# Will this change to a Trainium2 kernel pass its check?

The kernel runs 3 model parts in a row (gemma, jetmoe, whisper) on the 8 cores of one Trainium2 chip. It is written with Tile and Bass and kept as a source tree under src/, which a build step joins into one file. The check builds it, runs it in the instruction-level simulator with the race detector on, and compares the outputs with a reference. The source before the change passes.

## The change

~~~diff
--- a/src/common/exchange.py
+++ b/src/common/exchange.py
@@ -1,7 +1,7 @@
 from concourse.kernels.custom_comms import collective
 from src.common.hw import ALL, ALU, N_CORES, POOL
 from src.common.topology import arms, increments_to_root
-RING = 34
+RING = 40
 def open_exchange(k, outs, sends, lanes, stream, patient=True):
     program = k.program
     n = sends + lanes if program.exchanges else RING
@@ -120,6 +120,9 @@
     assert rows.shape[0] * N_CORES == x.shape[0]
     exchange.gather_rows(x[:, cols], rows)
 def hand_over_blocks(exchange, x, rows):
-    i, blocks = x.shape[0] // N_CORES, x.rearrange("p (c f) -> p c f", f=rows.shape[1])
-    exchange.everyone(blocks, rows, "R (c i) f -> S (R i) c f", sizes=dict(i=i))
+    i, width = x.shape[0] // N_CORES, rows.shape[1]
+    whole, rest = divmod(x.shape[1], width)
+    blocks = x[:, 0 : whole * width].rearrange("p (c f) -> p c f", f=width)
+    exchange.everyone(blocks, rows[0 : whole * i], "R (c i) f -> S (R i) c f", sizes=dict(i=i))
+    exchange.gather_rows(x[:, whole * width :], rows[whole * i : (whole + 1) * i, 0:rest])
 
--- a/src/gemma/body.py
+++ b/src/gemma/body.py
@@ -85,7 +85,7 @@
 def output(k, between):
     k.output_tiles()
     make_gain(k)
-    k.ex_out = open_exchange(k, [k.x1_own, *k.got, *k.next], 1 + sum(map(len, SENT)) + NT, 4, "c")
+    k.ex_out = open_exchange(k, [k.x1_own, *k.got, *k.next], 1 + sum(map(len, SENT)) + 2 * NT, 4, "c")
     send_x1(k)
     ends = [finish(k, t) for t in range(NT)]
     for t in range(NT):
--- a/src/gemma/config.py
+++ b/src/gemma/config.py
@@ -6,6 +6,7 @@
 HD = 256
 COLS = D // N_CORES
 OWN = T // NT // N_CORES
+NEXT = 2048
 FF = 9216
 FC = FF // N_CORES
 NG = 3
--- a/src/gemma/layer.py
+++ b/src/gemma/layer.py
@@ -1,7 +1,7 @@
 from src.common.hw import ALU, AX, BF16, DVE, F32, N_CORES, P
 from src.common.products import take
 from src.common.program import Layer
-from src.gemma.config import COLS, D, FC, GROUP, HD, KD, NG, NT, OWN, T
+from src.gemma.config import COLS, D, FC, GROUP, HD, KD, NEXT, NG, NT, OWN, T
 from src.gemma.plan import BANKS, REGIONS
 class Gemma(Layer):
     def __init__(self, program, out):
@@ -91,7 +91,7 @@
         self.got = [tile(f"got{t}", f"got{t}", [P, N_CORES, COLS]) for t in range(NT)]
         self.parts = [tile("parts", f"part{h}", [P, D // 2]) for h in range(2)]
         self.y2, self.pair = tile("sums", "y2", [P, COLS], F32), tile("pair", "pair", [P, 2, COLS], F32)
-        self.next = [tile("next", f"next{t}", [P, D]) for t in range(NT)]
+        self.next = [tile("next", f"next{t}", [P, NEXT]) for t in range(NT)]
         self.rows_out = [tile("rows", f"row_out{t}", [P, COLS]) for t in range(NT)]
         token = tile("rows", "token", [P, OWN], F32)
         self.nc.vector.tensor_reduce(
--- a/src/gemma/plan.py
+++ b/src/gemma/plan.py
@@ -14,7 +14,7 @@
     w1=area("H1"),
     w2=area("H2"),
     **{f"w_down{q}": area("D0 D1 D2", 10368 * q, 10368) for q in range(4)},
-    x1_own=area("D2", 15872, 2304),
+    x1_own=area("D2", 13824, 2304),
     hid=area("E", 0, 6912),
     hid_last=area("D3", 16384, 1536),
     hid_end=area("E", SLOT, 768),
@@ -23,7 +23,7 @@
     **{f"got{t}": area("F G", at, 4608) for t, at in enumerate((18432, 9216, 4608, 0))},
     parts=area("F G", 13824, 4608),
     own=area("D0 D1", 16384, 4608),
-    next=area("H2", 4736, 18432),
+    next=area("H2", 2304, 16384),
 )
 BANKS = dict(
     xT=(0, 1, 6), rot=7, k=2, v=3, q=(4, 5), scores=6, pT=1, mix=7,
--- a/src/jetmoe/body.py
+++ b/src/jetmoe/body.py
@@ -5,7 +5,7 @@
 from src.common.sync import section
 from src.jetmoe.combine import finish_sums, hand_on, send_rows, start_sums
 from src.jetmoe.config import (
-    AHEAD, BATCHES, BRANCH_AT, COMPLETE, DOWN, E, HALVES, HIDDEN, LAST, N_GROUPS, N_PIECES, SEND_BEHIND, SENDS, SHARED_AT, SUMS_AT, TB,
+    AHEAD, BATCHES, COMPLETE, DOWN, E, HALVES, HIDDEN, LAST, N_GROUPS, N_PIECES, SEND_BEHIND, SENDS, SHARED_AT, SUMS_AT, TB,
 )
 from src.jetmoe.dispatch import (
     evacuate_gathered, evacuate_half, evacuate_tile, gather_tile, norm_scales, slot_scales_prepare, sum_squares,
@@ -51,8 +51,8 @@
     k.ex_hidden = open_exchange(k, [k.hs_all, *landings], sends, 1, "b", patient=False)
 def connect(k, following):
     k.received_tiles(following)
-    k.remote = [k.s_recv, *k.y_recv, k.following]
-    k.ex = open_exchange(k, k.remote, SENDS, 1, "a", patient=False)
+    remote = [k.s_recv, *k.y_recv, k.following]
+    k.ex = open_exchange(k, remote, SENDS, 1, "a", patient=False)
 def shared_expert(k):
     play(k, "load_slots", STAGES)
 def gate_up_section(k, p):
@@ -105,7 +105,7 @@
     with section(k.tc, f"pieces{first}") as done:
         reached = take_pieces(k, p, done, first, end)
         p.settle(lambda: add_nothing(k))
-        done(*reached, k.hid, *(k.bank[b] for b in LAST_BANKS))
+        done(*reached, k.hid, k.c.zeros, *(k.bank[b] for b in LAST_BANKS))
 def last_section(k, p):
     with section(k.tc, "last") as done:
         take_pieces(k, p, done, SUMS_AT, len(DOWN))
@@ -121,11 +121,6 @@
         k.hidden += shared_gather_send(k, 2)
         k.ex_hidden.to_root(k.beside, everyone=True)
         load_window_starts(k)
-        k.ex_hidden.settle()
-        k.ex.meet(*k.remote)
-        k.free("sg")
-        overflow_check(k)
-        k.ring.feed("ring_end", range(BRANCH_AT, len(k.ring.pieces)))
     for arrival in k.hidden:
         k.ex_hidden.arrive(arrival)
     down_start_section(k, p)
@@ -138,10 +133,14 @@
 def down_and_sums(k, between):
     p = k.p
     shared_rows_exchange(k)
+    k.ex_hidden.settle()
     p.down.spent = p.spent
     rows_section(k, p)
     k.own_tiles()
     k.rows = {i: send_rows(k, i) for i in AHEAD}
+    k.free("slot0", "slot1", "slot2", "last")
+    k.ex.settle()
+    overflow_check(k)
     for i in AHEAD:
         for g in BATCHES[i]:
             start_sums(k, g)
@@ -150,6 +149,7 @@
         finish_batch(k, i)
         hand_on(k, i)
     k.handed = k.copied
+    k.last_rows_tile()
     last_section(k, p)
     k.free(*(f"slot{i}" for i in range(k.ring.n)))
     k.finished_tiles()
--- a/src/jetmoe/config.py
+++ b/src/jetmoe/config.py
@@ -20,8 +20,7 @@
 N_PIECES = ND * F // PIECE
 BLOCKS_PER_PIECE = PIECE // P
 RING = 14
-BRANCH_AT = 30
-SHARED_AT = 6
+SHARED_AT = 3
 BANKWISE = 3
 GROUPS = ((0, 6), (6, 4), (10, 3), (13, 3))
 N_GROUPS = len(GROUPS)
--- a/src/jetmoe/layer.py
+++ b/src/jetmoe/layer.py
@@ -3,7 +3,7 @@
 from src.common.ring import Ring
 from src.common.sync import Signals
 from src.jetmoe.config import (
-    BATCHES, CAP, D, DSL, FSJ, FSL, HIDDEN, IN_SBUF, LAST, ND, NF, N_GROUPS, OWN, PIECE, RING, T, TB, TURNS, batch_width,
+    AHEAD, BATCHES, CAP, D, DSL, FSJ, FSL, HIDDEN, IN_SBUF, LAST, ND, NF, N_GROUPS, OWN, PIECE, RING, T, TB, TURNS, batch_width,
 )
 from src.jetmoe.loads import weight_pieces
 from src.jetmoe.plan import BANKS, REGIONS
@@ -11,6 +11,7 @@
     def __init__(self, program, out, x_rows):
         super().__init__(program, "jetmoe", out, REGIONS, BANKS)
         self.x, self.x_rows, self.x_own = None, x_rows, None
+        self.ws = {}
         self.resume = None
         self.beside = []
         self.p = Pipeline(self)
@@ -24,7 +25,6 @@
         self.xT = [self.tile("xT", f"xT{i}", [P, ND, P]) for i in range(2)]
         self.bank = self.map.hold(range(N_BANKS), [P, 512])
         self.ssq, self.rstd = self.small("ssq", [P, TB], F32), self.small("rstd", [P, TB], F32)
-        self.products = []
         self.sg_s = self.small("sg_s", [P, FSL], F32)
         self.hs = [self.tile(region, f"hs{b}", [P, TURNS, 2, 16]) for b, region in enumerate(("small", "small", "more"))]
     def hidden_tiles(self):
@@ -56,9 +56,12 @@
         self.sg = self.tile("sg", "sg", [P, NF, CAP], F32)
         self.hid = self.tile("hid", "hid", [P, NF, CAP])
     def row_tiles(self):
-        self.free("slot10", "slot13", "hsT")
+        self.free("slot10", "hsT", "hT")
         self.yw = self.tile("yw", "yw", [P, ND, 2, N_CORES, 16])
-        self.y_send = [self.batch_tile("y_send", i) for i in range(len(BATCHES))]
+        self.y_send = [self.batch_tile("y_send", i) for i in AHEAD]
+    def last_rows_tile(self):
+        self.free("slot13")
+        self.y_send.append(self.batch_tile("y_send", LAST))
     def batch_tile(self, name, i):
         return self.tile(name + "_last" * (i == LAST), f"{name}{i}", [P, 2, batch_width(i)])
 class Pipeline(Signals):
--- a/src/jetmoe/loads.py
+++ b/src/jetmoe/loads.py
@@ -15,13 +15,11 @@
 def load_shared_down(k):
     k.wsd = k.small("wsd", [P, FSJ, DSL])
     k.stream.section("moe_wsd", [load(k.wsd, runs(k.ins["w_sd"][:, :]))])
-def load_shared(k):
-    k.ws, half = k.tile("ws", "ws", [P, 2, ND, FSL]), ND // 2
-    ws = [
-        (k.ws[:, n, ts(h, half)], runs(k.ins[name][:, :])[:, ts(h, half)])
-        for n, name in enumerate(("w_sg", "w_su")) for h in range(2)
-    ]
-    k.stream.section("moe_shared", [Load([k.ws], ws)])
+def load_shared(k, h):
+    half = ND // 2
+    ws = k.ws[h] = k.tile(("ws_first", "ws")[h], f"ws{h}", [P, 2, half, FSL])
+    pieces = [(ws[:, n], runs(k.ins[name][:, :])[:, ts(h, half)]) for n, name in enumerate(("w_sg", "w_su"))]
+    k.stream.section(f"moe_shared{h}", [Load([ws], pieces)])
 def weight_pieces(ins):
     pieces = []
     for name in ("w_gate", "w_up"):
--- a/src/jetmoe/overflow.py
+++ b/src/jetmoe/overflow.py
@@ -6,7 +6,7 @@
 from src.common.vectors import feature_blocks
 from src.jetmoe.config import CAP, D, E, EPS, ND, NF, ROWS, T, TB, WIN
 N = N_CORES + 1
-CHUNK = 32
+CHUNK = 64
 def overflow_limits(k):
     pool = k.nc.gpsimd
     k.groups = k.small("groups", [P, N])
@@ -48,8 +48,8 @@
     def tile(name, shape, dtype=BF16):
         return k.tile("dense", "dense_" + name, shape, dtype)[:]
     return dict(
-        x=tile("x", [P, N_CORES * k.x_rows.shape[1]]), w=tile("w", [P, ND, P]), wd=tile("wd", [P, NF, CHUNK]),
-        sg=tile("sg", [P, P], F32), rows=tile("rows", [P, CHUNK], F32), gates=tile("gates", [P, E]),
+        x=tile("x", [P, N_CORES * k.x_rows.shape[1]]), h=tile("h", [P, ND, P]), w=tile("w", [P, ND, P]),
+        wd=tile("wd", [P, NF, CHUNK]), sg=tile("sg", [P, P], F32), rows=tile("rows", [P, CHUNK], F32), gates=tile("gates", [P, E]),
         mine=tile("mine", [P, E], F32), **{name: tile(name, [P, 1], F32) for name in ("weight", "ssq", "eps", "std", "rstd")},
     )
 def normalize(k, s, t0):
@@ -61,7 +61,7 @@
     dma(out=s["gates"], in_=k.ins["gates"][bass.ds(t0, P), :])
     combine(nc, s["mine"], s["gates"], k.is_mine[:], ALU.mult)
     dve.tensor_reduce(s["weight"], s["mine"], AX, ALU.add)
-    square_sum(nc, x, s["ssq"], k.hT[:].rearrange("p j s -> p (j s)")[:, 0:D])
+    square_sum(nc, x, s["ssq"], s["h"].rearrange("p j s -> p (j s)"))
     dve.memset(s["eps"], EPS)
     rsqrt_by_root(nc, s["rstd"], s["ssq"], D, s["eps"], s["std"])
     dve.tensor_scalar(x, x, s["rstd"], None, ALU.mult)
@@ -69,14 +69,14 @@
     for j in range(ND):
         tb = k.bank[j % 2][:].bitcast(BF16)[:, 0:P]
         nc.tensor.transpose(tb, blocks[:, j, :], k.c.ident[:])
-        dve.tensor_scalar(k.hT[:, j, 0:P], tb, k.gT[:, j : j + 1], None, ALU.mult)
+        dve.tensor_scalar(s["h"][:, j, :], tb, k.gT[:, j : j + 1], None, ALU.mult)
 def hidden_block(k, s, f):
     nc = k.nc
     for m, name in enumerate(("w_gate", "w_up")):
         v = k.ins[name][:, :, :].rearrange("o (p j) f -> p (o j) f", p=P)
         nc.sync.dma_start(out=s["w"], in_=v[:, :, bass.ds(f * P, P)])
         ps = k.bank[2 * m + 2][:, 0:P]
-        accumulate(nc, ps, [(s["w"][:, j, :], k.hT[:, j, 0:P]) for j in range(ND)])
+        accumulate(nc, ps, [(s["w"][:, j, :], s["h"][:, j, :]) for j in range(ND)])
         if m == 0:
             nc.scalar.activation(s["sg"], ps, AF.Silu)
         else:
--- a/src/jetmoe/plan.py
+++ b/src/jetmoe/plan.py
@@ -3,10 +3,11 @@
 REGIONS = dict(
     gates=area("A", 4416, 160),
     small=area("H1", 0, 2 * SLOT),
-    ws=area("D2", 4608, 11264),
+    ws=area("D2", SLOT, 5632),
+    ws_first=area("H2", 18688, 5632),
     hT=area("D0 D1", 20992, 5376),
     last=area("C", 2 * SLOT, 1088),
-    more=area("H2", 4096, 640),
+    more=area("C", 17536, 448),
     xT=area("D0 D1", 26368, 8192),
     hsT=area("F", 13824, 4608),
     hsT_last=area("D0 D1", 34560, 1536),
@@ -22,7 +23,7 @@
     sg=area("H2", 4736, 14784),
     hid=area("D0 D1", 26368, 7392),
     yw=area("D2", SLOT, SLOT),
-    y_send=area("F G", 13920, 5120),
+    y_send=area("D0 D1", 20992, 5120),
     y_send_last=area("F G", 24576, 3072),
     slot0=area("H1", 2 * SLOT, SLOT),
     slot1=area("C", 0, SLOT),
@@ -38,7 +39,7 @@
     slot11=area("E", 0, SLOT),
     slot12=area("D0", SLOT, SLOT),
     slot13=area("G", 0, SLOT),
-    dense=area("H2", 4736, 11648),
+    dense=area("C"),
 )
 BANKS = dict(route=6, weigh=7)
 DOWN_BANKS = ((0, 3), (3, 3), (6, 2), (8, 2), (10, 3), (13, 3))
--- a/src/jetmoe/shared.py
+++ b/src/jetmoe/shared.py
@@ -5,7 +5,9 @@
     return k.bank[(0, 7)[b % 2]]
 def shared_products(k, b):
     out = shared_bank(k, b)[:, 0 : 2 * FSL].rearrange("p (n f) -> p n f", n=2)
-    k.products.append(accumulate(k.nc, out, [(k.xT[b % 2][:, j, :], k.ws[:, :, j, :]) for j in range(ND)]))
+    half = ND // 2
+    pairs = [(k.xT[b % 2][:, j, :], k.ws[j // half][:, :, j % half, :]) for j in range(ND)]
+    accumulate(k.nc, out, pairs)
 def shared_activate(k, b, p=None):
     nc, bank = k.nc, shared_bank(k, b)
     rs = k.rstd[:, b : b + 1]
--- a/src/schedule.py
+++ b/src/schedule.py
@@ -6,7 +6,7 @@
 from src.gemma.layer import Gemma
 from src.jetmoe import body as jetmoe_body
 from src.jetmoe.combine import collect, store as store_moe
-from src.jetmoe.config import AHEAD, BRANCH_AT, D as MOE_WIDTH, LAST, TB
+from src.jetmoe.config import AHEAD, LAST, TB
 from src.jetmoe.dispatch import spare_columns
 from src.jetmoe.layer import Jetmoe
 from src.jetmoe.loads import load_gates, load_shared, load_shared_down
@@ -26,20 +26,20 @@
         gemma_body.projection_and_norm(gemma)
         gemma_body.first_units(gemma)
         load_gates(moe)
-        load_shared(moe)
+        load_shared(moe, 1)
         feed(moe, range(4, 9))
         routing = route(moe)
         gemma_body.other_units(gemma, beside_units(moe, routing))
         gemma_body.output(gemma, beside_output(gemma, moe, routing))
         jetmoe_body.last_tile(moe)
         gemma.ex_out.settle()
-        gemma.free("late", "rows", "sums", "pair", "x1_own")
+        gemma.free("late", "rows", "sums", "pair", "x1_own", "next")
         jetmoe_body.connect(moe, [P, TEXT_WIDTH])
         jetmoe_body.shared_expert(moe)
-        moe.free("ws")
+        moe.free("ws", "ws_first", "more")
+        feed(moe, (10,), [10, *range(moe.ring.n, moe.ring.n + 2)])
         keep_own(gemma)
-        feed(moe, (9, 10), [9, 10, *range(moe.ring.n, BRANCH_AT)])
-        gemma.free("next")
+        moe.ring.feed("ring_end", range(moe.ring.n + 2, len(moe.ring.pieces)))
         moe.routed_tiles()
     jetmoe_body.routed_expert(moe)
     text = Whisper(program, program.outs[2], moe.following[0:TEXT_TOKENS, :])
@@ -68,10 +68,11 @@
     return between
 def beside_output(gemma, moe, routing):
     def resume():
-        feed(moe, (11, 12), after=gemma.ex_out.release(gemma.rows_out[NT - 1]))
+        feed(moe, (9, 11, 12), after=gemma.ex_out.release(gemma.rows_out[NT - 1]))
     moe.resume = resume
     def between(t):
         if t == 0:
+            load_shared(moe, 0)
             feed(moe, (1, 2))
             run(routing, 1)
         elif t == 1:
@@ -82,7 +83,7 @@
             gemma.free("hid")
             gemma.own_tile()
             feed(moe, (3,), after=gemma.ex_out.release(gemma.parts[1]), parts=BESIDE)
-            moe.x = [tile[:, 0:MOE_WIDTH] for tile in gemma.next]
+            moe.x = gemma.next
             moe.x_own = gemma.own
             moe.input_tiles()
             gemma.spare = spare_columns(moe)
~~~

## Review

The diff moves several regions in src/jetmoe/plan.py (ws, more, y_send, dense), adds ws_first and frees tiles in a new order. This look asks which byte ranges the moved regions share with the other MoE regions, slots included, before the change.

~~~text
$ cat -n src/jetmoe/plan.py | sed -n '1,60p'
1	from src.common.arena import SLOT, area
2	from src.common.hw import ACT, DVE
3	REGIONS = dict(
4	    gates=area("A", 4416, 160),
5	    small=area("H1", 0, 2 * SLOT),
6	    ws=area("D2", 4608, 11264),
7	    hT=area("D0 D1", 20992, 5376),
8	    last=area("C", 2 * SLOT, 1088),
9	    more=area("H2", 4096, 640),
10	    xT=area("D0 D1", 26368, 8192),
11	    hsT=area("F", 13824, 4608),
12	    hsT_last=area("D0 D1", 34560, 1536),
13	    s_send=area("D2", 2 * SLOT, 2048),
14	    hs_all=area("F", 0, 11264),
15	    next=area("F", 11264, 2560),
16	    s_recv=area("H2", 0, 4096),
17	    y_recv=area("A B", 0, 5120),
18	    y_recv_last=area("A B", 5120, 3072),
19	    near=area("E", 0, 8704),
20	    own=area("H2", 19520, 2560),
21	    own_last=area("H2", 22720, 1536),
22	    sg=area("H2", 4736, 14784),
23	    hid=area("D0 D1", 26368, 7392),
24	    yw=area("D2", SLOT, SLOT),
25	    y_send=area("F G", 13920, 5120),
26	    y_send_last=area("F G", 24576, 3072),
27	    slot0=area("H1", 2 * SLOT, SLOT),
28	    slot1=area("C", 0, SLOT),
29	    slot2=area("C", SLOT, SLOT),
30	    slot3=area("D0", 0, SLOT),
31	    slot4=area("D3", 0, SLOT),
32	    slot5=area("D3", SLOT, SLOT),
33	    slot6=area("H0", 0, SLOT),
34	    slot7=area("H0", SLOT, SLOT),
35	    slot8=area("H0", 2 * SLOT, SLOT),
36	    slot9=area("D2", 0, SLOT),
37	    slot10=area("D2", SLOT, SLOT),
38	    slot11=area("E", 0, SLOT),
39	    slot12=area("D0", SLOT, SLOT),
40	    slot13=area("G", 0, SLOT),
41	    dense=area("H2", 4736, 11648),
42	)
43	BANKS = dict(route=6, weigh=7)
44	DOWN_BANKS = ((0, 3), (3, 3), (6, 2), (8, 2), (10, 3), (13, 3))
45	CUT_BANKS = ({DVE: 0, ACT: 1}, {DVE: 2, ACT: 3}, {DVE: 4}, {ACT: 5})
46	TURN_BANKS = ((6, 7), (0, 1), (2, 3), (4, 5))
47	SUM_BANKS = ({DVE: 2, ACT: 3}, {DVE: 6, ACT: 7}, {ACT: 0}, {ACT: 1})
48	LAST_BANKS = (4, 5)
49	LATE_BANKS = (0, 1)
50	LATE, KEPT = ("own", "small", "y_recv_last", "y_send_last"), ("near", "next", "own_last")
~~~

The diff reorders free, settle and overflow_check in src/jetmoe/body.py. This look asks what order the routed expert follows there, from the slot stages on.

~~~text
$ cat -n src/jetmoe/body.py | sed -n '20,99p'
20	    shared_activate, shared_down_bank, shared_down_products, shared_gather_send, shared_products, shared_rows_exchange,
21	    shared_turn, take_shared_rows,
22	)
23	def preload(k, function):
24	    k.nc.scalar.preload_act_table(dict(silu=AF.Silu)[function])
25	STAGES = dict(
26	    preload=preload, resume=lambda k: k.resume(), squares=sum_squares, transpose=transpose_tile, gather=gather_tile, take=evacuate_tile, half=evacuate_half,
27	    norms=norm_scales, prepare_scales=slot_scales_prepare, gathered=evacuate_gathered,
28	    products=shared_products, activate=shared_activate, turn=shared_turn, load_slots=load_slots_in_use,
29	)
30	def early_tiles(k, step):
31	    order = (
32	        "squares:0 transpose:0 gather:0 take:0",
33	        "transpose:1 gather:1 half:1:0:act half:1:1:dve squares:1 preload:silu",
34	        "products:0",
35	        """norms:0:2 products:1 activate:0 activate:1 resume squares:2 transpose:2 gather:2 take:2 norms:2:3 turn:0
36	        products:2 activate:2 turn:1""",
37	    )
38	    play(k, order[step], STAGES)
39	    if step == TB - 1:
40	        k.hidden = shared_gather_send(k, 0)
41	def last_tile(k):
42	    order = """
43	        squares:3 transpose:3 gather:3 half:3:0:dve norms:3:4 half:3:1:dve turn:2 products:3 gathered prepare_scales
44	    """
45	    play(k, order, STAGES)
46	    k.hidden += shared_gather_send(k, 1)
47	def connect_hidden(k):
48	    k.hidden_tiles()
49	    landings = [tile for _, _, landing in k.beside for tile in landing]
50	    sends = len(HALVES) * len(HIDDEN) + len(k.beside)
51	    k.ex_hidden = open_exchange(k, [k.hs_all, *landings], sends, 1, "b", patient=False)
52	def connect(k, following):
53	    k.received_tiles(following)
54	    k.remote = [k.s_recv, *k.y_recv, k.following]
55	    k.ex = open_exchange(k, k.remote, SENDS, 1, "a", patient=False)
56	def shared_expert(k):
57	    play(k, "load_slots", STAGES)
58	def gate_up_section(k, p):
59	    nc = k.nc
60	    with section(k.tc, "gate_up") as done:
61	        k.shape_reg = nc.tensor.shape_register(0)
62	        nc.tensor.move_shape([k.shape_reg], [[(1, k.n_slots)]])
63	        shared_activate(k, TB - 1, p)
64	        gate_projection(k, p)
65	        activate_gate(k, p)
66	        up_projection(k, p)
67	        multiply_up(k, p)
68	        used = [k.hsT[-1], k.hs_last, k.sg_last, k.rstd, k.c.ident, k.rs_wide, k.pick, k.slot_rstd]
69	        done(p.tile3, 4, *used, k.hid, *k.bank, *k.ring.read())
70	        done(p.upped, N_BANKS, k.sg, k.hT)
71	def down_start_section(k, p):
72	    with section(k.tc, "down_start") as done:
73	        p.down = Reader(k.ring, k.nc.tensor, p, 2 * N_PIECES, len(DOWN), P)
74	        down_pieces(k, p, range(SHARED_AT))
75	        k.nc.tensor.wait_ge(p.upped, N_BANKS)
76	        for b in range(TB):
77	            shared_down_products(k, p, b)
78	        take_shared_rows(k, p)
79	        done(p.sent, TB, k.s_send, k.hs_all, k.wsd, *(shared_down_bank(k, b) for b in range(2)))
80	        summing = [k.bank[b] for b, (first, _) in enumerate(DOWN_BANKS) if first < DOWN[0][3]]
81	        done(p.summed, TB, k.hid, *summing, *k.ring.read())
82	def take_pieces(k, p, done, first, end):
83	    last = [n for n in range(first, end) if not k.ring.has_later(2 * N_PIECES + n)]
84	    for count, n in enumerate(last):
85	        done(p.spent, count + 1, k.ring.slots[(2 * N_PIECES + n) % k.ring.n])
86	    down_pieces(k, p, range(first, end))
87	    return p.spent, len(last)
88	def cut_and_copy(k, p, groups):
89	    for which in (DVE, ACT):
90	        for g in groups:
91	            cut_windows(k, p, g, which)
92	        for g in groups:
93	            copy_rows(k, p, g, which)
94	def rows_section(k, p):
95	    with section(k.tc, "rows") as done:
96	        take_pieces(k, p, done, SHARED_AT, COMPLETE[0] + 2)
97	        turn_windows(k, p, 0)
98	        turn_windows(k, p, 1)
99	        cut_and_copy(k, p, [g for i in AHEAD for g in BATCHES[i]])
~~~

Lines 71-96 of src/jetmoe/body.py showed SHARED_AT splitting the down pieces between two sections, with ring.has_later and ring.read deciding the releases. Ring feeds also change in src/schedule.py. How does src/common/ring.py place pieces in slots and which waits guard a refill?

~~~text
$ cat -n src/common/ring.py | sed -n '1,80p'
1	from math import prod
2	from typing import NamedTuple
3	from src.common.hw import ts
4	from src.common.sync import section
5	class Piece(NamedTuple):
6	    src: object
7	    shape: tuple
8	class Ring:
9	    def __init__(self, program, n, pieces):
10	        self.tc, self.nc, sems = program.tc, program.nc, program.sems
11	        self.fed, self.freed, self.issued = sems.ring("fed", n), sems.get("freed"), sems.get("issued")
12	        self.n, self.pieces, self.slots = n, list(pieces), {}
13	        self.parts = [1] * len(self.pieces)
14	        self.used = {}
15	    def feed(self, name, numbers, after=None, parts=1):
16	        sync = self.nc.sync
17	        with section(self.tc, name, after) as done:
18	            done(self.issued, 1, *(self.slots[slot] for slot in sorted({i % self.n for i in numbers})))
19	            sync.sem_inc(self.issued, 1)
20	            for i in numbers:
21	                if i >= self.n:
22	                    sync.wait_ge(self.freed, i - self.n + 1)
23	                src, shape = self.pieces[i]
24	                dst, self.parts[i], width = self._place(i, shape), parts, shape[-1] // parts
25	                for n in range(parts):
26	                    at = (slice(None),) * len(shape) + (ts(n, width),)
27	                    sync.dma_start(out=dst[at], in_=src[at]).then_inc(self.fed[i % self.n], 16)
28	    def _place(self, i, shape):
29	        dst = self.slots[i % self.n][:, 0 : prod(shape)]
30	        return dst.rearrange("p (a d) -> p a d", a=shape[0]) if len(shape) == 2 else dst
31	    def wait(self, engine, i):
32	        engine.wait_ge(self.fed[i % self.n], 16 * sum(self.parts[i % self.n : i + 1 : self.n]))
33	    def piece(self, i):
34	        self.used[i % self.n] = self.slots[i % self.n]
35	        return self.slots[i % self.n]
36	    def read(self):
37	        used, self.used = list(self.used.values()), {}
38	        return used
39	    def has_later(self, i):
40	        return i + self.n < len(self.pieces)
41	    def last_pieces(self):
42	        return [i for i in range(len(self.pieces)) if not self.has_later(i)]
43	class Sums:
44	    def __init__(self, banks, spans, width, stride):
45	        self.banks, self.spans, self.width, self.stride = banks, spans, width, stride
46	    def find(self, n):
47	        return next((b, n - first) for b, (first, count) in enumerate(self.spans) if first <= n < first + count)
48	    def opens(self, n):
49	        return self.find(n)[1] == 0
50	    def completes(self, n):
51	        b, place = self.find(n)
52	        return place == self.spans[b][1] - 1
53	    def __getitem__(self, n):
54	        b, place = self.find(n)
55	        return self.banks[b][:, place * self.stride : place * self.stride + self.width]
56	    def all_of(self, b):
57	        columns = self.banks[b][:, 0 : self.spans[b][1] * self.stride]
58	        return columns.rearrange("p (a s) -> p a s", s=self.stride)[:, :, 0 : self.width]
59	def spans(count, per_bank):
60	    return [(first, min(per_bank, count - first)) for first in range(0, count, per_bank)]
61	class Reader:
62	    def __init__(self, ring, engine, signal, first, pieces, block, spent=None):
63	        self.ring, self.engine, self.signal, self.first, self.spent = ring, engine, signal, first, spent
64	        self.left = [prod(ring.pieces[first + n].shape) // block for n in range(pieces)]
65	        self.waited = 0
66	    def piece(self, n):
67	        while self.waited <= n:
68	            self.ring.wait(self.engine, self.first + self.waited)
69	            self.waited += 1
70	        return self.ring.piece(self.first + n)
71	    def took(self, n, instruction, *sems):
72	        self.left[n] -= 1
73	        if self.left[n] == 0:
74	            sems = [*sems, self.ring.freed]
75	            if self.spent is not None and not self.ring.has_later(self.first + n):
76	                sems.append(self.spent)
77	        self.signal(instruction, *sems)
~~~

Lines 15-35 of src/common/ring.py showed each feed queueing its waits on freed and its loads in order on the sync queue, so an early ring_end feed holds up later sync work. What do src/schedule.py's feed and surrounding order set before and after that feed?

~~~text
$ cat -n src/schedule.py | sed -n '16,95p'
16	from src.whisper.config import D as TEXT_WIDTH, T as TEXT_TOKENS
17	from src.whisper.layer import Whisper
18	BESIDE = 8
19	def schedule(program):
20	    with program.tc.manual_schedule():
21	        gemma = Gemma(program, program.outs[0])
22	        gemma_body.prologue(gemma)
23	        gemma_body.attention(gemma)
24	        moe = Jetmoe(program, program.outs[1], gemma.own_rows)
25	        moe.beside = [sent_rows(gemma)]
26	        gemma_body.projection_and_norm(gemma)
27	        gemma_body.first_units(gemma)
28	        load_gates(moe)
29	        load_shared(moe)
30	        feed(moe, range(4, 9))
31	        routing = route(moe)
32	        gemma_body.other_units(gemma, beside_units(moe, routing))
33	        gemma_body.output(gemma, beside_output(gemma, moe, routing))
34	        jetmoe_body.last_tile(moe)
35	        gemma.ex_out.settle()
36	        gemma.free("late", "rows", "sums", "pair", "x1_own")
37	        jetmoe_body.connect(moe, [P, TEXT_WIDTH])
38	        jetmoe_body.shared_expert(moe)
39	        moe.free("ws")
40	        keep_own(gemma)
41	        feed(moe, (9, 10), [9, 10, *range(moe.ring.n, BRANCH_AT)])
42	        gemma.free("next")
43	        moe.routed_tiles()
44	    jetmoe_body.routed_expert(moe)
45	    text = Whisper(program, program.outs[2], moe.following[0:TEXT_TOKENS, :])
46	    with program.tc.manual_schedule():
47	        jetmoe_body.down_and_sums(moe, lambda: (whisper_body.first_stages(text), store_rows(gemma)))
48	        gemma.map.close()
49	        moe.map.let_go(*(bank for bank in range(N_BANKS) if bank not in LATE_BANKS))
50	        moe.free(*(region for region in moe.map.regions if region not in (*LATE, *KEPT)))
51	        whisper_body.token_path(
52	            text, moe.handed, lambda: jetmoe_body.finish_last(moe),
53	            [lambda: collect(moe, AHEAD), lambda: collect(moe, (LAST,))],
54	            [lambda: store_moe(moe, AHEAD), lambda: store_moe(moe, (LAST,))],
55	        )
56	def feed(moe, slots, pieces=None, **how):
57	    moe.slots(*slots)
58	    moe.ring.feed(f"ring{slots[0]}", pieces or slots, **how)
59	def beside_units(moe, routing):
60	    def between(n):
61	        if n == NT:
62	            moe.program.rank(POOL)
63	        elif n == 2 * NT:
64	            feed(moe, (0,))
65	            load_shared_down(moe)
66	        elif n > 2 * NT:
67	            run(routing, 1)
68	    return between
69	def beside_output(gemma, moe, routing):
70	    def resume():
71	        feed(moe, (11, 12), after=gemma.ex_out.release(gemma.rows_out[NT - 1]))
72	    moe.resume = resume
73	    def between(t):
74	        if t == 0:
75	            feed(moe, (1, 2))
76	            run(routing, 1)
77	        elif t == 1:
78	            gemma.free("got0")
79	            feed(moe, (13,), parts=BESIDE)
80	            run(routing)
81	        elif t == NT - 1:
82	            gemma.free("hid")
83	            gemma.own_tile()
84	            feed(moe, (3,), after=gemma.ex_out.release(gemma.parts[1]), parts=BESIDE)
85	            moe.x = [tile[:, 0:MOE_WIDTH] for tile in gemma.next]
86	            moe.x_own = gemma.own
87	            moe.input_tiles()
88	            gemma.spare = spare_columns(moe)
89	        elif t == NT + 1:
90	            gemma.free("got1", "got2", "got3", "parts")
91	            jetmoe_body.connect_hidden(moe)
92	        if t >= NT - 1:
93	            jetmoe_body.early_tiles(moe, t - NT + 1)
94	    return between
~~~

Lines 33-43 of src/schedule.py showed next, x1_own and the received tiles placed around connect; s_recv at H2 0-4096 now meets next at H2 2304-18688, and the diff drops k.ex.meet. What do open_exchange and meet in src/common/exchange.py wait on before peers may write?

~~~text
$ cat -n src/common/exchange.py | sed -n '1,80p'
1	from concourse.kernels.custom_comms import collective
2	from src.common.hw import ALL, ALU, N_CORES, POOL
3	from src.common.topology import arms, increments_to_root
4	RING = 34
5	def open_exchange(k, outs, sends, lanes, stream, patient=True):
6	    program = k.program
7	    n = sends + lanes if program.exchanges else RING
8	    assert sends + lanes <= RING
9	    program.exchanges += 1
10	    block = k.tc.collective(replica_groups=ALL, shared_outs=[o[:] for o in outs], sems=n, stream=stream)
11	    return Exchange(k.tc, block, n - sends - lanes, sends, patient)
12	class Exchange:
13	    def __init__(self, tc, block, spare, sends, patient):
14	        self.tc, self.block, self.patient = tc, block, patient
15	        self.cc = block.__enter__()
16	        slots = list(self.cc.sems)[spare:]
17	        self.arrivals, self.lanes = slots[:sends], slots[sends:]
18	        self.unread = []
19	    def _begin(self, tracked):
20	        lane = None
21	        if tracked:
22	            lane = self.lanes.pop(0)
23	            self.lanes.append(lane)
24	            while self.patient and any(u[0] is lane for u in self.unread):
25	                self._settle_oldest()
26	        return self.arrivals.pop(0), lane
27	    def _sent(self, lane=None, count=0, srcs=()):
28	        if lane is not None:
29	            self.unread.append((lane, count, list(srcs)))
30	        if self.block is not None:
31	            self.block.__exit__(None, None, None)
32	            self.block = None
33	    def meet(self, *outs):
34	        self.cc.wait_entry_barrier(synchronizes=[o[:] for o in outs])
35	        self._sent()
36	    def everyone(self, dst, src, repeat=None, tracked=True, later=False, **pattern):
37	        arrived, lane = self._begin(tracked)
38	        if repeat is not None:
39	            pattern["repeat"] = repeat
40	        inc = self.cc.remote_dma_broadcast_einops(dst, src, remote_sem=arrived, local_sem=lane, **pattern)
41	        self._sent(lane, self.tc.nc.gpsimd.remote_dma_broadcast_local_sem_inc, [src])
42	        if later:
43	            return arrived, inc, dst
44	        self.arrive((arrived, inc, dst))
45	    def gather(self, dst, src):
46	        self.everyone(dst, src, _pattern("R p -> S p R", src))
47	    def gather_rows(self, dst, src):
48	        self.everyone(dst, src, _pattern("R p -> S (R p)", src))
49	    def gather_in_turn(self, dst, src):
50	        self.everyone(dst, src, _pattern("R i -> S (i R)", src))
51	    def scatter(self, dst, src, **how):
52	        return self.everyone(dst, src, rearrange=_pattern("R (S i) -> S i R", src), **how)
53	    def scatter_rows(self, dst, src, **how):
54	        sizes = dict(i=src.shape[0] // N_CORES)
55	        return self.everyone(dst, src, rearrange=_pattern("R (S i) -> S (R i)", src), sizes=sizes, **how)
56	    def scatter_blocks(self, dst, src, n, **how):
57	        i, blocks = src.shape[0] // N_CORES, src.rearrange("p (c f) -> p c f", c=n)
58	        return self.everyone(dst, blocks, rearrange="R (S i) c f -> S (c i) R f", sizes=dict(i=i), **how)
59	    def arrive(self, arrival):
60	        slot, inc, dst = arrival
61	        self.cc.wait_inc(slot, inc, acquire=[dst])
62	    def pair(self, moves, beside=()):
63	        arrived, lane = self._begin(True)
64	        share = 16 // len(moves(0))
65	        for core in arms(self.tc, [POOL]):
66	            self.cc.remote_dma_fused(
67	                [
68	                    core.transfer(core.rank ^ flip, range(n * share, (n + 1) * share), pieces, arrived)
69	                    for n, (flip, pieces) in enumerate(moves(core.rank % 2))
70	                ],
71	                local_sem=lane,
72	            )
73	            for issue in beside:
74	                issue(core)
75	        every = [piece for parity in range(2) for _, pieces in moves(parity) for piece in pieces]
76	        self._sent(lane, 16, [src for _, src in every])
77	        self.cc.wait_inc(arrived, 16, acquire=[dst for dst, _ in every])
78	    def to_root(self, parts, everyone=False):
79	        self.in_arms(self.sends_to_root(parts, everyone))
80	        self._sent()
~~~

Lines 33-44 of src/common/exchange.py showed meet as an explicit entry barrier synchronising the shared outputs; those lines did not show settle or release. hand_over_blocks now sends twice per tile. What do settle, release and lane counting do?

~~~text
$ cat -n src/common/exchange.py | sed -n '78,128p'
78	    def to_root(self, parts, everyone=False):
79	        self.in_arms(self.sends_to_root(parts, everyone))
80	        self._sent()
81	    def in_arms(self, issue):
82	        for core in arms(self.tc, [POOL]):
83	            issue(core)
84	    def sends_to_root(self, parts, everyone=False):
85	        arrivals = [self._begin(False)[0] for _ in parts]
86	        def issue(core):
87	            for arrived, (slot, src, landing) in zip(arrivals, parts):
88	                if core.rank or everyone:
89	                    how = dict(dma_engine_mask=core.engines_to(0), **core.target(0))
90	                    self.cc.remote_dma(slot(core.rank), src, remote_sem=arrived, local_sem=None, **how)
91	            for arrived, (slot, src, landing) in zip(arrivals, parts):
92	                if not core.rank:
93	                    self.cc.wait_inc(arrived, increments_to_root(everyone), acquire=landing)
94	        return issue
95	    def _settle_oldest(self):
96	        lane = self.unread[0][0]
97	        mine = [u for u in self.unread if u[0] is lane]
98	        self.unread = [u for u in self.unread if u[0] is not lane]
99	        srcs = [src for u in mine for src in u[2]]
100	        return self.cc.wait_inc(lane, sum(u[1] for u in mine), acquire_for_writing=srcs, block_collective=True)
101	    def release(self, tile):
102	        wait = None
103	        while any(src.tensor.name == tile[:].tensor.name for u in self.unread for src in u[2]):
104	            wait = self._settle_oldest()
105	        return wait
106	    def settle(self):
107	        while self.unread:
108	            self._settle_oldest()
109	    @property
110	    def last_trigger(self):
111	        return self.cc.last_trigger
112	def _pattern(rows, src):
113	    free = " ".join("abc"[: len(src.shape) - 1])
114	    return f"{rows.replace(' ->', f' {free} ->')} {free}"
115	def sum_over_cores(tc, part, total):
116	    collective(tc, "AllReduce", ALU.add, ALL, ins=[part[:, :]], outs=[total[:, :]])
117	def gather_over_cores(tc, part, whole):
118	    collective(tc, "AllGather", ALU.bypass, ALL, ins=[part[:, :]], outs=[whole[:, :]])
119	def hand_over(exchange, x, rows, cols=slice(None)):
120	    assert rows.shape[0] * N_CORES == x.shape[0]
121	    exchange.gather_rows(x[:, cols], rows)
122	def hand_over_blocks(exchange, x, rows):
123	    i, blocks = x.shape[0] // N_CORES, x.rearrange("p (c f) -> p c f", f=rows.shape[1])
124	    exchange.everyone(blocks, rows, "R (c i) f -> S (R i) c f", sizes=dict(i=i))
~~~

Lines 95-108 of src/common/exchange.py showed settle waiting lane by lane until no send is unread, and release until no unread send reads the given tile; a tile's two sends take different lanes (lines 22-23). How did the overflow check and the ring_end feed follow one another in the old src/jetmoe/body.py?

~~~text
$ cat -n src/jetmoe/body.py | sed -n '99,178p'
99	        cut_and_copy(k, p, [g for i in AHEAD for g in BATCHES[i]])
100	        for i in AHEAD:
101	            done(p.rows[BATCHES[i][-1]], 2, k.y_send[i])
102	        done(p.rows[BATCHES[AHEAD[-1]][-1]], 2, k.yw, k.c.ident, k.hid, *k.bank)
103	        k.nc.gpsimd.wait_ge(k.ring.freed, SEND_BEHIND)
104	def pieces_section(k, p, first, end):
105	    with section(k.tc, f"pieces{first}") as done:
106	        reached = take_pieces(k, p, done, first, end)
107	        p.settle(lambda: add_nothing(k))
108	        done(*reached, k.hid, *(k.bank[b] for b in LAST_BANKS))
109	def last_section(k, p):
110	    with section(k.tc, "last") as done:
111	        take_pieces(k, p, done, SUMS_AT, len(DOWN))
112	        for g in BATCHES[LAST]:
113	            turn_windows(k, p, g)
114	        cut_and_copy(k, p, BATCHES[LAST])
115	        used = {b for g in BATCHES[LAST] for b in (*CUT_BANKS[g].values(), *TURN_BANKS[g])}
116	        done(p.rows[N_GROUPS - 1], 2, k.yw, k.c.ident, k.hid, k.y_send[LAST], *(k.bank[b] for b in sorted(used)))
117	def routed_expert(k):
118	    p = k.p
119	    gate_up_section(k, p)
120	    with k.tc.manual_schedule():
121	        k.hidden += shared_gather_send(k, 2)
122	        k.ex_hidden.to_root(k.beside, everyone=True)
123	        load_window_starts(k)
124	        k.ex_hidden.settle()
125	        k.ex.meet(*k.remote)
126	        k.free("sg")
127	        overflow_check(k)
128	        k.ring.feed("ring_end", range(BRANCH_AT, len(k.ring.pieces)))
129	    for arrival in k.hidden:
130	        k.ex_hidden.arrive(arrival)
131	    down_start_section(k, p)
132	    k.free("hs_all")
133	    k.row_tiles()
134	def overflow_check(k):
135	    flag = k.nc.values_load(k.flag[:], min_val=0, max_val=N_CORES * E + E)
136	    with k.tc.If(flag > 0):
137	        recompute_dense(k)
138	def down_and_sums(k, between):
139	    p = k.p
140	    shared_rows_exchange(k)
141	    p.down.spent = p.spent
142	    rows_section(k, p)
143	    k.own_tiles()
144	    k.rows = {i: send_rows(k, i) for i in AHEAD}
145	    for i in AHEAD:
146	        for g in BATCHES[i]:
147	            start_sums(k, g)
148	    pieces_section(k, p, COMPLETE[0] + 2, SUMS_AT)
149	    for i in AHEAD:
150	        finish_batch(k, i)
151	        hand_on(k, i)
152	    k.handed = k.copied
153	    last_section(k, p)
154	    k.free(*(f"slot{i}" for i in range(k.ring.n)))
155	    k.finished_tiles()
156	    k.ex_root = open_exchange(k, k.finished, len(BATCHES), 0, "c")
157	    between()
158	    for g in BATCHES[LAST]:
159	        start_sums(k, g)
160	    k.rows[LAST] = send_rows(k, LAST)
161	    k.ex_root.meet(*k.finished)
162	    k.ex.settle()
163	def finish_batch(k, i):
164	    k.ex.arrive(k.rows[i])
165	    for g in BATCHES[i]:
166	        finish_sums(k, g)
167	def finish_last(k):
168	    finish_batch(k, LAST)
169	    k.map.let_go()
170	    k.free(*LATE)
~~~

Lines 117-166 of src/jetmoe/body.py showed the old branch after k.ex.meet with ring_end behind it, and one free of all slots after last_section (line 154). The diff frees slot0 to slot2 before the last sections. Which piece counts, DOWN, COMPLETE and SUMS_AT in src/jetmoe/config.py decide each slot's last reader?

~~~text
$ cat -n src/jetmoe/config.py | sed -n '1,70p'
1	from src.common.hw import EIGHT, N_CORES, P
2	T = 512
3	TB = T // P
4	D = 2048
5	ND = D // P
6	E = 8
7	F = 2816
8	NF = F // P
9	FS = 1408
10	FSL = FS // N_CORES
11	OWN = T // N_CORES
12	ROWS = OWN // TB
13	EPS = 1e-5
14	CAP = 168
15	WIN = 32
16	STRIDE = 170
17	PER_BANK = 3
18	UNIT = 2048
19	PIECE = 2 * UNIT
20	N_PIECES = ND * F // PIECE
21	BLOCKS_PER_PIECE = PIECE // P
22	RING = 14
23	BRANCH_AT = 30
24	SHARED_AT = 6
25	BANKWISE = 3
26	GROUPS = ((0, 6), (6, 4), (10, 3), (13, 3))
27	N_GROUPS = len(GROUPS)
28	BATCHES = ((0,), (1,), (2, 3))
29	AHEAD, LAST = (0, 1), 2
30	IN_SBUF = (2, 4, 6)
31	DOWN = [(r, 2, 0, 10) for r in range(0, 22, 2)] + [(r, min(5, 22 - r), 10, 6) for r in range(0, 22, 5)]
32	COMPLETE = (10, 10, 15, 15)
33	SUMS_AT = 14
34	SEND_BEHIND = 2 * N_PIECES + COMPLETE[0] + 1
35	FSJ = FSL // 16
36	HALVES = ((0, 6), (6, FSJ))
37	TURNS = HALVES[0][1]
38	HIDDEN = ((0, 2), (2, 3), (3, TB))
39	DSL = D // N_CORES
40	SENDS = 1 + len(BATCHES) + 2
41	def batch_columns(i):
42	    first, (last, n) = GROUPS[BATCHES[i][0]][0], GROUPS[BATCHES[i][-1]]
43	    return slice(first * P, (last + n) * P)
44	def batch_width(i):
45	    return batch_columns(i).stop - batch_columns(i).start
46	def in_batch(g):
47	    i = next(i for i, groups in enumerate(BATCHES) if g in groups)
48	    return i, GROUPS[g][0] * P - batch_columns(i).start
49	def input_shard_spec() -> dict[str, tuple]:
50	    return {
51	        "w_gate": (EIGHT, None, None),
52	        "w_up": (EIGHT, None, None),
53	        "w_down": (EIGHT, None, None),
54	        "w_sg": (None, EIGHT),
55	        "w_su": (None, EIGHT),
56	        "w_sd": (None, EIGHT),
57	    }
~~~

Lines 20-38 of src/jetmoe/config.py give eleven gate and up pieces each and sixteen down pieces, so 38 pieces over 14 slots. The new ring_end feed signals issued behind the freed waits of pieces 14 and 15. Does a section in src/common/sync.py make a later reader of those slots wait for issued?

~~~text
$ cat -n src/common/sync.py | sed -n '1,60p'
1	from contextlib import contextmanager
2	from concourse import mybir
3	from src.common.hw import SP, engine
4	class Semaphores:
5	    def __init__(self, tc):
6	        self.tc, self.held = tc, {}
7	    def get(self, name):
8	        if name not in self.held:
9	            self.held[name] = self.tc.alloc_semaphore(name)
10	        return self.held[name]
11	    def ring(self, name, n):
12	        return [self.get(f"{name}{i}") for i in range(n)]
13	    def engines(self, *names):
14	        return [self.get(f"by_{name}") for name in names]
15	@contextmanager
16	def section(tc, name, after=None):
17	    listed = {}
18	    def done(sem, value, *tiles):
19	        listed.setdefault((sem, value), []).extend(tile[:] for tile in tiles)
20	    with tc.tile_critical(name=name, done=listed) as inner:
21	        if after is not None:
22	            start_after(tc, inner, after)
23	        yield done
24	def start_after(tc, instruction, earlier, reason="(no reason given)"):
25	    info = mybir.DependencyInfo(mybir.DependencyClass.Sync, mybir.DependencyReason.DATA)
26	    tc.add_manual_dep(instruction, earlier.ins.name, info, reason=reason)
27	def no_wait(tc, later, earlier, reason):
28	    tc.declare_no_dep(later.ins, earlier.ins, reason=reason)
29	def look_back(nc, *spent, on=SP):
30	    waiter = engine(nc, on)
31	    waiter.keepalive_nop([waiter.lower_ap(tile[:]) for tile in spent])
32	def in_turn(completed, jobs, first=0):
33	    for n, (on, issue, sem) in enumerate(jobs):
34	        on.wait_ge(completed, first + n + 1)
35	        issue().then_inc(sem, 1)
36	class Signals:
37	    def __init__(self, sems, *names, **rings):
38	        self.owed = []
39	        for name in names:
40	            setattr(self, name, sems.get(name))
41	        for name, n in rings.items():
42	            setattr(self, name, sems.ring(name, n))
43	    def __call__(self, instruction, *sems):
44	        queue = [*self.owed, *sems]
45	        if queue:
46	            instruction.then_inc(queue[0], 1)
47	        self.owed = queue[1:]
48	    def settle(self, issue):
49	        while self.owed:
50	            self(issue())
~~~

Lines 15-23 of src/common/sync.py showed that section passes its done list to tile_critical; those lines did not show who waits on issued. The gate_up section follows ring_end and lists the ring slots. Which page or library lines say how tile_critical waits at entry and uses done?

~~~text
$ grep -rnE tile_critical docs
(library or docs, not printed)
~~~

The grep pointed to docs/trainium-docs/programming-models/02-tile.md, lines 118-140, for the body and done rules. Which engines wait at the start of a section, for which earlier section's done pairs, and how is a reused semaphore such as issued counted?

~~~text
$ cat -n docs/trainium-docs/programming-models/02-tile.md | sed -n '112,172p'
(library or docs, not printed)
~~~

Lines 147-157 of that page say that later code waits for a listed tile's value if it depends on what the section did with that tile, and that a shared semaphore counts on across sections. So gate_up likely waits for ring_end's issued increment. Who increments freed, and which readers run in gate_up?

~~~text
$ grep -rnE 'freed\b|Reader\(|\.issued|ring\.feed|\.took\(|def keep_own|def (gate_projection|read_pieces|projection)|"more"' src
src/jetmoe/down.py:29:            p.down.took(n, mm, *([ends[blk]] if last and blk in ends else ()))
src/jetmoe/body.py:73:        p.down = Reader(k.ring, k.nc.tensor, p, 2 * N_PIECES, len(DOWN), P)
src/jetmoe/body.py:103:        k.nc.gpsimd.wait_ge(k.ring.freed, SEND_BEHIND)
src/jetmoe/body.py:128:        k.ring.feed("ring_end", range(BRANCH_AT, len(k.ring.pieces)))
src/jetmoe/layer.py:29:        self.hs = [self.tile(region, f"hs{b}", [P, TURNS, 2, 16]) for b, region in enumerate(("small", "small", "more"))]
src/jetmoe/routed.py:17:        self.reader = Reader(k.ring, k.nc.tensor, p, phase * N_PIECES, N_PIECES, P)
src/jetmoe/routed.py:26:            self.reader.took(i, mm, *[p.filled] * (last and sums.completes(f)))
src/jetmoe/routed.py:30:def gate_projection(k, p):
src/jetmoe/routed.py:46:    freed = {(0, PER_BANK * b): lambda b=b: wait(p.gated, b + 1) for b in range(N_BANKS)}
src/jetmoe/routed.py:48:    Projection(k, p, 1).run(order + [(j, f) for j in range(BANKWISE, ND) for f in range(NF)], freed)
src/whisper/layer.py:15:        self.X1, self.X2 = tile("far", "X1", [P, NK, T]), tile("more", "X2", [P, NK, T])
src/whisper/layer.py:17:        self.vr, self.vo = tile("more", "vr", [P, NF, 192]), tile("far", "vo", [P, NF, 128])
src/schedule.py:58:    moe.ring.feed(f"ring{slots[0]}", pieces or slots, **how)
src/gemma/down.py:63:def keep_own(k):
src/gemma/body.py:58:def projection_and_norm(k):
src/common/ring.py:11:        self.fed, self.freed, self.issued = sems.ring("fed", n), sems.get("freed"), sems.get("issued")
src/common/ring.py:18:            done(self.issued, 1, *(self.slots[slot] for slot in sorted({i % self.n for i in numbers})))
src/common/ring.py:19:            sync.sem_inc(self.issued, 1)
src/common/ring.py:22:                    sync.wait_ge(self.freed, i - self.n + 1)
src/common/ring.py:74:            sems = [*sems, self.ring.freed]
~~~

The grep answered that Reader.took (ring.py:71-77) is what increments freed, from routed.py:26 and down.py:29, and that routed.py:17 gives the gate Reader piece 0 on the tensor engine. It showed keep_own only as a definition, so its body stays open. The question for this run is whether the ring_end feed and gate_up wait on each other.

## Verdict

1. Before, schedule.py:41 fed pieces 9, 10 and 14-29 in one section; ring.py:18-19 signals issued before its freed waits. Feed ring_end came after gate_up (body.py:119, 128).
2. Now section ring10 feeds 10, 14 and 15, and ring_end feeds 16-37 before gate_up. The sync queue meets wait_ge(freed, 1) and wait_ge(freed, 2) for pieces 14 and 15 (ring.py:21-22) before ring_end's sem_inc(issued).
3. Pieces 16-37 cover all 14 slots, so ring_end lists every slot under issued. With done, later code waits for a listed tile's value if it depends on what the section did with that tile; the value is counted on from earlier sections. The tensor engine reads slots in gate_up (body.py:64, 69; routed.py:17), so it waits for ring_end's issued.
4. freed comes from Reader.took (ring.py:71-77), called in routed.py:26 and down.py:29, thus in gate_up or later. Sync waits for freed, the tensor engine for issued: a cycle. This weighs most.
5. Slots: down piece n lies in slot (22+n) mod 14. Slots 0, 1, 2 and 13 end at n=6, 7, 8 and 5, inside rows_section (3-11); slot10 at n=2, in down_start. The early frees of these slots are closed.
6. Exchange: a tile's two sends take different lanes (exchange.py:22-23); settle, and release for that tile, wait for those still unread (exchange.py:95-108).
7. Open: the barrier without k.ex.meet, freeing more before settle, keep_own's body, and bank 4 if the overflow branch runs. They weigh less than step 4.

Forecast: deadlock.

## The check

~~~text
tile_stack_gemma_jetmoe_whisper_b.py: 50 modules, 3254 lines
E   concourse.bass_interp.DeadlockException: Deadlock detected!
Core 7 deadlocked waiting for Sem165 (tile3), sem=2 is_ge 4 in I-5700
Core 7 deadlocked waiting for Sem165 (tile3), sem=2 is_ge 3 in I-4927
Core 7 deadlocked waiting for Sem206 (issued), sem=7 is_ge 8 in I-30153
Core 7 deadlocked waiting for Sem166 (scales), sem=0 is_ge 1 in I-4964
Core 7 deadlocked waiting for Sem205 (freed), sem=0 is_ge 1 in I-4806
(cores stuck: [0, 1, 2, 3, 4, 5, 6, 7]; every core's waits and its program are in check.log)
1 failed
~~~

## Finding the cause

The run confirmed the cycle: issued stands at 7 of 8 and freed at 0 of 1. This look asks which engines hold I-30153 and I-4806, and what waits behind them in the log.

~~~text
$ grep -rnE 'I-30153\b|I-4806\b|I-4927\b|I-5700\b|I-4964\b' check.log
17: Core 7 deadlocked waiting for Sem165 (tile3), sem=2 is_ge 4 in instruction I-5700
18: Core 7 deadlocked waiting for Sem165 (tile3), sem=2 is_ge 3 in instruction I-4927
19: Core 7 deadlocked waiting for Sem206 (issued), sem=7 is_ge 8 in instruction I-30153
20: Core 7 deadlocked waiting for Sem166 (scales), sem=0 is_ge 1 in instruction I-4964
21: Core 7 deadlocked waiting for Sem205 (freed), sem=0 is_ge 1 in instruction I-4806
6625: Core 5 deadlocked waiting for Sem165 (tile3), sem=2 is_ge 4 in instruction I-5700
6626: Core 5 deadlocked waiting for Sem165 (tile3), sem=2 is_ge 3 in instruction I-4927
6627: Core 5 deadlocked waiting for Sem206 (issued), sem=7 is_ge 8 in instruction I-30153
6628: Core 5 deadlocked waiting for Sem166 (scales), sem=0 is_ge 1 in instruction I-4964
6629: Core 5 deadlocked waiting for Sem205 (freed), sem=0 is_ge 1 in instruction I-4806
9668: I-4807:  SP DMACopy no_sync_deps=[I-4806] wait:S[issued]>=2 out=[dt.bfloat16@jetmoe_ring0_3445_set:[[4096, 128], [1, 4096]]] in=[dt.bfloat16@jetmoe_w_up_set+12288:[[45056, 128], [1, 4096]]] queue=qSPDynamicHW mode=Copy oob_is_err=True cce_op=AluOpType.bypass single_packet=False ant_dge_precooked=True  update:S[fe
10674: Core 6 deadlocked waiting for Sem165 (tile3), sem=2 is_ge 4 in instruction I-5700
10675: Core 6 deadlocked waiting for Sem165 (tile3), sem=2 is_ge 3 in instruction I-4927
10676: Core 6 deadlocked waiting for Sem206 (issued), sem=7 is_ge 8 in instruction I-30153
10677: Core 6 deadlocked waiting for Sem166 (scales), sem=0 is_ge 1 in instruction I-4964
10678: Core 6 deadlocked waiting for Sem205 (freed), sem=0 is_ge 1 in instruction I-4806
11678: I-5701:  PL RemoteDMABroadcastHostgenTriggerAnt deps=[I-4562] no_sync_deps=[I-5700] out=[dt.bfloat16@jetmoe_hs_all_4560_set+4992:[[5632, 128], [1, 640]]] in=[dt.bfloat16@jetmoe_hsT2_4559_set+12288:[[768, 16], [1, 640]]] contiguous_bytes=1280 remote_sem=153 remote_sem_name=collective_28_88 local_sem_update=SyncUp
25209: Core 2 deadlocked waiting for Sem165 (tile3), sem=2 is_ge 4 in instruction I-5700
25210: Core 2 deadlocked waiting for Sem165 (tile3), sem=2 is_ge 3 in instruction I-4927
25211: Core 2 deadlocked waiting for Sem206 (issued), sem=7 is_ge 8 in instruction I-30153
25212: Core 2 deadlocked waiting for Sem166 (scales), sem=0 is_ge 1 in instruction I-4964
25213: Core 2 deadlocked waiting for Sem205 (freed), sem=0 is_ge 1 in instruction I-4806
37220: I-4807:  SP DMACopy no_sync_deps=[I-4806] wait:S[issued]>=2 out=[dt.bfloat16@jetmoe_ring0_3445_set:[[4096, 128], [1, 4096]]] in=[dt.bfloat16@jetmoe_w_up_set+12288:[[45056, 128], [1, 4096]]] queue=qSPDynamicHW mode=Copy oob_is_err=True cce_op=AluOpType.bypass single_packet=False ant_dge_precooked=True  update:S[f
38499: Core 3 deadlocked waiting for Sem165 (tile3), sem=2 is_ge 4 in instruction I-5700
38500: Core 3 deadlocked waiting for Sem165 (tile3), sem=2 is_ge 3 in instruction I-4927
[cut]
~~~

Line 9668 of check.log shows SP's I-4807 following I-4806, so SP holds I-4806 on freed. What does the SP program do around I-4806, in particular at keep_own and ring_end, and which of it would wait behind the feed?

~~~text
$ cat -n check.log | sed -n '9655,9715p'
9655	 critical_4037_moe_shared0_inner:
9656	 tile_context_88_test_tile_stack_gemma_jetmoe_whisper_b_after_critical_4037_moe_shared0:
9657	 critical_4045_ring1_inner:
9658	 tile_context_88_test_tile_stack_gemma_jetmoe_whisper_b_after_critical_4045_ring1:
9659	 critical_4183_ring13_inner:
9660	 tile_context_88_test_tile_stack_gemma_jetmoe_whisper_b_after_critical_4183_ring13:
9661	 critical_4436_ring3_inner:
9662	 tile_context_88_test_tile_stack_gemma_jetmoe_whisper_b_after_critical_4436_ring3:
9663	 critical_4620_ring9_inner:
9664	 tile_context_88_test_tile_stack_gemma_jetmoe_whisper_b_after_critical_4620_ring9:
9665	 critical_4802_ring10_inner:
9668	 I-4807:  SP DMACopy no_sync_deps=[I-4806] wait:S[issued]>=2 out=[dt.bfloat16@jetmoe_ring0_3445_set:[[4096, 128], [1, 4096]]] in=[dt.bfloat16@jetmoe_w_up_set+12288:[[45056, 128], [1, 4096]]] queue=qSPDynamicHW mode=Copy oob_is_err=True cce_op=AluOpType.bypass single_packet=False ant_dge_precooked=True  update:S[fed0]+=16 layer=timed_kernel
9669	 I-4808:  SP EventSemaphore no_sync_deps=[I-4807] wait:S[freed]>=2  layer=timed_kernel
9670	 I-4809:  SP DMACopy no_sync_deps=[I-4808] wait:S[issued]>=3 out=[dt.bfloat16@jetmoe_ring1_4043_set:[[4096, 128], [1, 4096]]] in=[dt.bfloat16@jetmoe_w_up_set+16384:[[45056, 128], [1, 4096]]] queue=qSPDynamicHW mode=Copy oob_is_err=True cce_op=AluOpType.bypass single_packet=False ant_dge_precooked=True  update:S[fed1]+=16 layer=timed_kernel
9671	 I-13775:  SP br no_sync_deps=[I-4809] target=tile_context_88_test_tile_stack_gemma_jetmoe_whisper_b_after_critical_4802_ring10  layer=timed_kernel
9672	 tile_context_88_test_tile_stack_gemma_jetmoe_whisper_b_after_critical_4802_ring10:
9673	 I-30146:  SP EventSemaphore wait:S[DMAHW6_88]>=16 wait:S[load17]>=64  layer=timed_kernel
9674	 I-30147:  SP EventSemaphore wait:S[load18]>=64 wait:S[load19]>=64  layer=timed_kernel
9675	 I-4811:  SP DMACopy deps=[I-4430,I-4246] wait:S[DMAHW2_88]>=16 out=[dt.bfloat16@gemma_own_4429_set:[[2304, 16], [288, 8], [1, 288]]] in=[dt.bfloat16@gemma_own_rows_set:[[288, 16], [4608, 8], [1, 288]]] queue=qSPDynamicHW mode=Copy oob_is_err=True cce_op=AluOpType.bypass single_packet=False ant_dge_precooked=True  update:S[DMAHW2_88]+=16 layer=timed_kernel
9676	 I-30148:  SP EventSemaphore wait:S[DMAHW7_88]>=16  layer=timed_kernel
9677	 I-4812:  SP DMACopy deps=[I-4359,I-4430] no_sync_deps=[I-4811] wait:S[DMAHW3_88]>=16 out=[dt.bfloat16@gemma_own_4429_set+73728:[[2304, 16], [288, 8], [1, 288]]] in=[dt.bfloat16@gemma_own_rows_set+36864:[[288, 16], [4608, 8], [1, 288]]] queue=qSPDynamicHW mode=Copy oob_is_err=True cce_op=AluOpType.bypass single_packet=False ant_dge_precooked=True  update:S[DMAHW3_88]+=16 layer=timed_kernel
9678	 I-30149:  SP EventSemaphore wait:S[DMAHW4_88]>=16  layer=timed_kernel
[cut]
~~~

The printed log lines show only SP. Besides them, keep_own stands between the two feeds in src/schedule.py. Which engines and queues do keep_own and load_window_starts use?

~~~text
$ grep -rnE 'def keep_own|def store_rows|def load_window_starts|k\.starts|nc\.sync\b|dma_start\(' src
src/jetmoe/overflow.py:56:    nc, dve, dma = k.nc, k.nc.vector, k.nc.sync.dma_start
src/jetmoe/overflow.py:77:        nc.sync.dma_start(out=s["w"], in_=v[:, :, bass.ds(f * P, P)])
src/jetmoe/overflow.py:87:    k.nc.sync.dma_start(out=s["wd"], in_=v[:, :, bass.ds(c0, CHUNK)])
src/jetmoe/overflow.py:91:    k.nc.sync.dma_start(out=out, in_=s["rows"])
src/jetmoe/overflow.py:100:            nc.sync.dma_start(out=more[mine, :], in_=total[bass.ds(rank * ROWS + b * P, ROWS), cols])
src/jetmoe/route.py:106:    k.starts = k.small("starts", [1, E + 1], I32)
src/jetmoe/route.py:107:    k.nc.vector.tensor_scalar(k.starts[:, 0:E], ps[:, 0:E], float(CAP - WIN), None, ALU.min)
src/jetmoe/route.py:108:    k.nc.vector.tensor_scalar(k.starts[:, E : E + 1], ps[:, E : E + 1], float(CAP), 16.0, ALU.min, ALU.max)
src/jetmoe/route.py:114:def load_window_starts(k):
src/jetmoe/route.py:115:    k.start_of = [0, *load_starts(k, k.starts[0:1, 1:E], [DVE, ACT], 0, CAP - WIN)]
src/jetmoe/route.py:117:    (k.n_slots,) = load_starts(k, k.starts[0:1, E : E + 1], [PE], 16, CAP)
src/gemma/down.py:63:def keep_own(k):
src/common/stream.py:19:        sync, pieces, count = self.nc.sync, [], [0] * SLOTS
src/common/stream.py:30:                    sync.dma_start(out=dst, in_=src).then_inc(at[0], 16)
src/common/stream.py:33:            start = self.nc.sync.dma_start(out=dst, in_=src)
src/common/stream.py:38:            self.nc.scalar.dma_start(out=dst, in_=src)
src/common/stream.py:41:            engine(self.nc, which).dma_start(out=dst, in_=src)
src/common/ring.py:16:        sync = self.nc.sync
src/common/ring.py:27:                    sync.dma_start(out=dst[at], in_=src[at]).then_inc(self.fed[i % self.n], 16)
src/common/hw.py:24:    return {PE: nc.tensor, DVE: nc.vector, ACT: nc.scalar, POOL: nc.gpsimd, SP: nc.sync}[which]
~~~

The log answered that SP holds I-4806 on freed in ring10, with keep_own's copies and I-4817, the increment of issued to 8, behind it, while PE holds I-30153 at gate_up's entry. load_window_starts shows no DMA in the printed lines. Does moving pieces 14 and 15 behind ring_end's own increment clear this cycle?

The message names freed at 0 of 1 (I-4806, SP) and issued at 7 of 8 (I-30153, PE). The changed src/schedule.py gives section ring10 the pieces 10, 14 and 15, then opens ring_end for 16 onward, still ahead of gate_up. ring.py:18-22 signals issued at a section's start and waits for freed before refills. SP thus stops in ring10 at piece 14; ring_end's increment I-4817 stands behind it in check.log. PE enters gate_up, whose slots ring_end lists, and waits for that eighth increment before it can take piece 0 and raise freed. Neither advances; the tile3 and scales waits are likely followers. The old feed put 14-29 behind one increment, and ring_end came after gate_up.

~~~diff
--- a/src/schedule.py
+++ b/src/schedule.py
@@ -37,9 +37,9 @@
         jetmoe_body.connect(moe, [P, TEXT_WIDTH])
         jetmoe_body.shared_expert(moe)
         moe.free("ws", "ws_first", "more")
-        feed(moe, (10,), [10, *range(moe.ring.n, moe.ring.n + 2)])
+        feed(moe, (10,))
         keep_own(gemma)
-        moe.ring.feed("ring_end", range(moe.ring.n + 2, len(moe.ring.pieces)))
+        moe.ring.feed("ring_end", range(moe.ring.n, len(moe.ring.pieces)))
         moe.routed_tiles()
     jetmoe_body.routed_expert(moe)
     text = Whisper(program, program.outs[2], moe.following[0:TEXT_TOKENS, :])
~~~

With ring10 holding piece 10 alone, SP should reach the eighth issued increment without a freed wait, PE should enter gate_up, and freed should then release pieces 14 to 37. The check likely passes; the dropped meet and the early free of more were not fully closed.

~~~text
tile_stack_gemma_jetmoe_whisper_b.py: 50 modules, 3254 lines
Relative error of output 0 in the simulator: 8.000e-03
Relative error of output 1 in the simulator: 9.048e-03
Relative error of output 2 in the simulator: 1.020e-02
1 passed
~~~

The fix was run again with one part left out at a time (lines of the changed kernel):
- src/schedule.py:40: needed; without it: E   concourse.bass_interp.DeadlockException: Deadlock detected!
- src/schedule.py:42: needed; without it: E   concourse.bass_interp.DeadlockException: Deadlock detected!

## Why

In src/common/ring.py, Ring.feed increments issued first, then waits on freed before each piece from 14 on. The changed src/schedule.py fed pieces 10, 14 and 15 in section ring10 and opened ring_end, which lists all 14 slots under issued, before gate_up. SP stopped in ring10 with freed at 0 of 1, ring_end's increment queued behind it; PE, whose Reader.took calls increment freed, waited for issued at 7 of 8. Moving pieces 14 and 15 into ring_end passed. Leaving out either edit deadlocked, on semaphores not printed; without the second, no feed holds pieces 14 and 15.

In the source before the change and in the version that passed, each feed opened before gate_up incremented issued ahead of SP's first wait on freed; in the failing version ring_end's increment stood behind two such waits.

Read before the verdict: src/jetmoe/plan.py:1-60, src/jetmoe/body.py:20-99, src/common/ring.py:1-80, src/schedule.py:16-95, src/common/exchange.py:1-80, src/common/exchange.py:78-128, src/jetmoe/body.py:99-178, src/jetmoe/config.py:1-70, src/common/sync.py:1-60, docs/trainium-docs/programming-models/02-tile.md:112-172.
